# Will this change to a Trainium2 kernel pass its check?

The kernel runs 3 model parts in a row (beit, qwen317, starcoder3) on the 8 cores of one Trainium2 chip. It is written with Tile and Bass and kept as a source tree under src/, which a build step joins into one file. The check builds it, runs it in the instruction-level simulator with the race detector on, and compares the outputs with a reference. The source before the change passes.

## The change

~~~diff
--- a/src/beit/mix.py
+++ b/src/beit/mix.py
@@ -1,10 +1,10 @@
 from src.beit.config import DH, HEADS, TILES
-from src.beit.scores import READ
+from src.beit.scores import READ, done
 from src.common import turn
-from src.common.core import ALU
+from src.common.core import ALU, BF
 from src.common.order import after
 def turn_head(k, n, head):
-    k.pe.wait_ge(k.s[f"r{head}"], 2 * (READ + n + 1))
+    k.pe.wait_ge(k.s[f"r{head}"], done(n))
     turn.transposes(k, 2 * n + head, k["p"][:, n % 2, head, :], TILES)
     turn.copy_out(k, 2 * n + head, k["pt"][:, head, :], TILES, act=head == 1)
 def emit(k, n):
@@ -12,16 +12,19 @@
     pe.wait_ge(k.s["r2"], 2 * (READ + n))
     for head in range(HEADS):
         pe.wait_ge(k.s["tb"], 2 * n + head + 1)
+        e = slice(head * DH, head * DH + DH)
         for r in range(TILES):
-            i = pe.matmul(k.ps[2][:, head * 128 : head * 128 + 128], k["v"][:, r, head * 128 : head * 128 + 128], k["pt"][:, head, r * 128 : r * 128 + 128],
-                          start=r == 0, stop=r == TILES - 1, skip_group_check=True)
+            i = pe.matmul(k.ps[2][:, e], k["pt"][:, head, r * 128 : r * 128 + 128], k["v"][:, r, e], start=r == 0, stop=r == TILES - 1, skip_group_check=True)
     i.then_inc(k.s["a.av"], 1)
-    for head in range(HEADS):
-        mine, ones = (slice(0, DH), slice(DH, 128)) if head == 0 else (slice(DH, 128), slice(0, DH))
-        c = slice(head * 128, head * 128 + 128)
-        after(v.reciprocal(out=k["rec"][mine, 0:128], in_=k.ps[2][ones, c]), k.s["a.av"], n + 1).then_inc(dv, 1)
-    for head in range(HEADS):
-        mine = slice(0, DH) if head == 0 else slice(DH, 128)
-        i = v.tensor_tensor(out=k["mixT"][mine, n % 2, :], in0=k.ps[2][mine, head * 128 : head * 128 + 128], in1=k["rec"][mine, 0:128], op=ALU.mult)
-        after(i, dv, 4 * n + head + 1).then_inc(dv, 1)
+    v.wait_ge(k.s["r0"], done(n))
+    after(v.reciprocal(out=k["rcp"][:, n % 2, :], in_=k["psum"][:, n % 2, :]), k.s["r1"], done(n)).then_inc(dv, 1)
+    v.wait_ge(k.s["a.av"], n + 1)
+    wide = k["rcp"][:, n % 2, :].unsqueeze(2).to_broadcast([128, HEADS, DH])
+    out, ps = (t.rearrange("p (h d) -> p h d", h=HEADS) for t in (k["mixn"][:, n % 2, :], k.ps[2][:, 0:128]))
+    after(v.tensor_tensor(out=out, in0=ps, in1=wide, op=ALU.mult), dv, 2 * n + 1).then_inc(dv, 1)
+def flip(k, n):
+    k.pe.wait_ge(k.s["a.dv"], 2 * n + 2)
+    out = k.ps[2][:].bitcast(BF)[:, 512:640]
+    k.pe.transpose(out, k["mixn"][:, n % 2, :], k["ident"][:]).then_inc(k.s["a.t1"], 1)
+    after(k.act.copy(out=k["mixT"][:, n % 2, :], in_=out), k.s["a.t1"], n + 1).then_inc(k.s["a.me"], 1)
 
--- a/src/beit/oproj.py
+++ b/src/beit/oproj.py
@@ -4,7 +4,7 @@
 def emit(k, n):
     if n == 0:
         stream.need(k, W_O)
-    k.pe.wait_ge(k.s["a.dv"], 4 * n + 4)
+    k.pe.wait_ge(k.s["a.me"], n + 1)
     for h in range(2):
         i = k.pe.matmul(k.ps[2][:, h * 512 : h * 512 + 512], k["mixT"][:, n % 2, :], k["b_wo"][:, h * 512 : h * 512 + 512], start=True, stop=True)
     i.then_inc(k.s["a.op"], 1)
--- a/src/beit/plan.py
+++ b/src/beit/plan.py
@@ -4,14 +4,14 @@
 WEIGHTS = [("b_wqkv", (128, KT, 384), BF), ("b_wo", (128, 1024), BF), ("b_wup", (128, KT, HID), BF), ("b_wdn", (128, KH, 1024), BF)]
 OWNED = [("xo", (128, TILES, 128), BF), ("xb", (128, TILES, 128), F32), ("y0", (128, TILES, 128), BF), ("bl", (128, 128), F32), ("bm", (128, 128), F32)]
 ATTEND = [
-    ("x80", (OWN, 1024), BF), ("xn", (OWN, 1024), BF), ("hs0", (128, KT, OWN), BF), ("hc", (128, KT, T), BF), ("v", (128, TILES, 256), BF),
+    ("x80", (OWN, 1024), BF), ("xn", (OWN, 1024), BF), ("hs0", (128, KT, OWN), BF), ("hc", (128, KT, T), BF), ("v", (128, TILES, 128), BF),
     ("qT", (128, T), BF), ("kT", (128, T), BF), ("pb", (128, HEADS, 1152), BF), ("pt", (128, HEADS, T), BF),
-    ("rec", (128, 128), F32), ("mixT", (128, 2, 128), BF), ("nmax", (128, 2, HEADS), F32),
+    ("psum", (128, 2, HEADS), F32), ("rcp", (128, 2, HEADS), F32), ("mixn", (128, 2, 128), BF), ("mixT", (128, 2, 128), BF), ("nmax", (128, 2, HEADS), F32),
     ("st80", (OWN, 12), F32), ("mv80", (OWN, 2), F32), ("ve80", (OWN, 1), F32), ("rs80", (OWN, 1), F32),
 ]
 FFN = [("fc", (128, 2, KT, 128), BF), ("hid", (128, 2, HID), BF), ("hidT", (128, 2, KH, 128), BF)]
 ARRIVE = [("hr", (128, 2, 8, KT // 2 * OWN), BF)]
-SEMS = ("c.x", "c.xo", "c.pb", "l.dve", "l.pool", "l.pe", "l.act", "q.pe", "q.dve", "q.act", "a.sc", "a.mx", "a.av", "a.dv", "a.op", "o.pl")
+SEMS = ("c.x", "c.xo", "c.pb", "l.dve", "l.pool", "l.pe", "l.act", "q.pe", "q.dve", "q.act", "a.sc", "a.mx", "a.av", "a.dv", "a.t1", "a.me", "a.op", "o.pl")
 FAR = ("x.h0", "x.h1") + tuple(f"x.s{n}" for n in range(TILES)) + tuple(f"x.g{n}" for n in range(TILES)) + ("x.y0",)
 def place(k):
     arena.place(k, WEIGHTS, arena.WA, arena.WB)
--- a/src/beit/qkv.py
+++ b/src/beit/qkv.py
@@ -36,9 +36,7 @@
                           start=False, stop=kt == KT - 1, skip_group_check=True)
         if t >= 3:
             i.then_inc(k.s["q.pe"], 1)
-    dst = k["v"][:].rearrange("p i (a d) -> p i a d", d=64)[:, :, 0:4:3, :]
-    src = k.ps[2][:, 0:640].rearrange("p (i a d) -> p i a d", a=2, d=64)
-    k.act.wait_ge(k.s["c.dve"], 12)
-    after(k.act.copy(out=dst[:, 0:4], in_=src[:, 0:4]), k.s["q.pe"], 3).then_inc(k.s["r2"], 1)
-    after(k.dve.tensor_copy(out=dst[:, 4], in_=src[:, 4]), k.s["q.pe"], 4).then_inc(k.s["r2"], 1)
+    dst, src = k["v"][:].rearrange("p i e -> p (i e)"), k.ps[2]
+    after(k.act.copy(out=dst[:, 0:512], in_=src[:, 0:512]), k.s["q.pe"], 3).then_inc(k.s["r2"], 1)
+    after(k.dve.tensor_copy(out=dst[:, 512:640], in_=src[:, 512:640]), k.s["q.pe"], 4).then_inc(k.s["r2"], 1)
 
--- a/src/beit/scores.py
+++ b/src/beit/scores.py
@@ -1,8 +1,8 @@
-from src.beit.config import DH, HEADS, ORDER, T
+from src.beit.config import DH, ORDER, T
 from src.common.core import ACTF, ALU, AX
 from src.common.order import after
 READ = 2
-def emit(k, n, head):
+def matmul(k, n, head):
     pe, ps, i = k.pe, k.ps[head], ORDER[n]
     e = slice(head * DH, head * DH + DH)
     pe.wait_ge(k.s[f"r{head}"], 2 * (READ + n))
@@ -16,8 +16,11 @@
         pe.matmul(ps[:, a:b], k["qT"][e, i * 128 : i * 128 + 128], k["kT"][e, a:b], start=True, stop=False)
         last = pe.matmul(ps[:, a:b], k["anti"][:], k["pb"][:, head, at + a : at + b], start=False, stop=True)
     last.then_inc(k.s["a.sc"], 1)
+def soft(k, n, head):
     s, m = 2 * n + head, k["nmax"][:, n % 2, head : head + 1]
-    after(k.dve.tensor_reduce(out=m, in_=ps[:, 0:T], axis=AX.X, op=ALU.max, negate=True), k.s["a.sc"], s + 1).then_inc(k.s["a.mx"], 1)
-    i = k.act.activation(out=k["p"][:, n % 2, head, :], in_=ps[:, 0:T], func=ACTF.Exp, bias=m, scale=1.0)
+    after(k.dve.tensor_reduce(out=m, in_=k.ps[head][:, 0:T], axis=AX.X, op=ALU.max, negate=True), k.s["a.sc"], s + 1).then_inc(k.s["a.mx"], 1)
+    i = k.act.activation(out=k["p"][:, n % 2, head, :], in_=k.ps[head][:, 0:T], func=ACTF.Exp, bias=m, scale=1.0, accum_out=k["psum"][:, n % 2, head : head + 1])
     after(i, k.s["a.mx"], s + 1).then_inc(k.s[f"r{head}"], 2)
+def done(n):
+    return 2 * (READ + n + 1)
 
--- a/src/common/consts.py
+++ b/src/common/consts.py
@@ -2,16 +2,15 @@
 from src.common.order import after
 MASKED = -(2.0**100)
 SEMS = ("c.dve", "c.pool")
-DVE_ALL, POOL_ALL = 15, 4
 TABLE = [
     ("ident", (128, 128), BF), ("anti", (128, 128), BF), ("mask", (128, 128), BF), ("same", (128, 16), F32), ("mean8", (128, 128), F32),
-    ("spread", (8, 128), BF), ("ones", (1, 512), BF), ("ones32", (1, 128), F32), ("eps6", (1, 3), F32), ("eps5", (1, 3), F32), ("mhalf", (128, 4), F32), ("ones128", (128, 128), BF),
+    ("spread", (8, 128), BF), ("ones", (1, 512), BF), ("ones32", (1, 128), F32), ("eps6", (1, 3), F32), ("eps5", (1, 3), F32), ("mhalf", (128, 4), F32),
 ]
 def emit(k):
     v, g, dv, pl = k.dve, k.pool, k.s["c.dve"], k.s["c.pool"]
     fills = [(k["ident"][:], 0.0), (k["anti"][:], 0.0), (k["mask"][:], 0.0), (k["spread"][:], 0.0), (k["ones"][:], 1.0), (k["ones32"][:], 1.0),
              (k["mhalf"][:], -0.5), (k["eps6"][:], 0.0), (k["eps6"][:, 1:2], 1e-6), (k["eps5"][:], 0.0), (k["eps5"][:, 1:2], 1e-5),
-             (k["v"][:, :, 64:192], 1.0), (k["ones128"][:], 1.0)]
+             ]
     for n, (ap, value) in enumerate(fills):
         i = v.memset(ap, value)
         (after(i, dv, n) if n in (8, 10) else i).then_inc(dv, 1)
@@ -22,5 +21,5 @@
         after(g.affine_select(out=t, in_=t, compare_op=op, fill=fill, base=base, pattern=pattern, channel_multiplier=1), dv, n + 1).then_inc(pl, 1)
     after(v.tensor_reduce(out=k["same"][:], in_=k["ident"][:].rearrange("p (c t) -> p t c", t=16), axis=AX.X, op=ALU.add), pl, 1).then_inc(dv, 1)
     wide = k["same"][:].unsqueeze(1).to_broadcast([128, 8, 16])
-    after(v.tensor_scalar(out=k["mean8"][:].rearrange("p (c t) -> p c t", t=16), in0=wide, scalar1=0.125, scalar2=None, op0=ALU.mult), dv, 14).then_inc(dv, 1)
+    after(v.tensor_scalar(out=k["mean8"][:].rearrange("p (c t) -> p c t", t=16), in0=wide, scalar1=0.125, scalar2=None, op0=ALU.mult), dv, 12).then_inc(dv, 1)
 
--- a/src/qwen317/mix.py
+++ b/src/qwen317/mix.py
@@ -2,10 +2,16 @@
 from src.common.core import ALU
 from src.common.order import after
 from src.qwen317.config import HEADS
-def emit(k, j, gs, v, g):
+def divide(k, j, gs):
+    v, pn, n = k.dve, k.s["n.pn"], 128 * (j + 1)
+    sem, value = groups.free(gs)
+    after(v.reciprocal(out=k["qrc"][:, j, :], in_=k["qsum"][:, j, :]), k.s[sem], value + 2).then_inc(pn, 1)
+    for h in range(HEADS):
+        i = v.tensor_scalar(out=k["qp"][:, j, h, 0:n], in0=k["qp"][:, j, h, 0:n], scalar1=k["qrc"][:, j, h : h + 1], scalar2=None, op0=ALU.mult)
+        after(i, pn, 3 * j + 1).then_inc(pn, 1)
+def emit(k, j, v, g):
     pe, n = k.pe, j + 1
-    sem, value = groups.free(gs)
-    pe.wait_ge(k.s[sem], value + 2)
+    pe.wait_ge(k.s["n.pn"], 3 * j + 3)
     pe.wait_ge(k.s["tb"], v)
     out = k.ps[3][:].bitcast(k["qp"].dtype)[:, 0 : n * 256]
     for r in range(n):
@@ -17,12 +23,9 @@
     groups.begin(k, g)
     pe.wait_ge(k.s["tb"], v + 1)
     ps = groups.pair(k, g)
-    for at, lhs in ((0, lambda r: k["qv"][:, r, :]), (512, lambda r: k["ones128"][:])):
-        for r in range(n):
-            i = pe.matmul(ps[:, at : at + 256], lhs(r), k["qpt"][:, r * 256 : r * 256 + 256], start=r == 0, stop=r == n - 1)
+    for r in range(n):
+        i = pe.matmul(ps[:, 0:256], k["qraw"][:, r, 384:512], k["qpt"][:, r * 256 : r * 256 + 256], start=r == 0, stop=r == n - 1)
     i.then_inc(k.s["mm"], 1)
-    sem, value = groups.free(g)
-    after(k.dve.reciprocal(out=k["qrec"][:], in_=ps[:, 512:768]), k.s["mm"], g + 1).then_inc(k.s[sem], 1)
-    i = k.dve.tensor_tensor(out=k["qmixT"][:, j, :], in0=ps[:, 0:256], in1=k["qrec"][:], op=ALU.mult)
-    after(i, k.s[sem], value + 1).then_inc(k.s[sem], 1)
+    sem, _ = groups.free(g)
+    after(k.dve.tensor_copy(out=k["qmixT"][:, j, :], in_=ps[:, 0:256]), k.s["mm"], g + 1).then_inc(k.s[sem], 2)
 
--- a/src/qwen317/plan.py
+++ b/src/qwen317/plan.py
@@ -1,15 +1,15 @@
 from src.common import arena
 from src.common.core import BF, F32
 from src.qwen317.config import CHUNKS, HALF, HEADS, HID, KH, KT
-TABLES = [("cos", (128, CHUNKS, 64), BF), ("sin", (128, CHUNKS, 64), BF), ("rot1", (128, CHUNKS, 2, 128), F32), ("rot2", (128, CHUNKS, 2, 128), F32)]
+TABLES = [("cos", (128, CHUNKS, 64), BF), ("sin", (128, CHUNKS, 64), BF), ("rot1", (128, CHUNKS, 384), BF), ("rot2", (128, CHUNKS, 384), BF)]
 OWNED = [("qx2", (128, CHUNKS, 256), F32), ("y1", (128, CHUNKS, 256), BF)]
 ATTEND = [
-    ("qraw", (128, 512), F32), ("qa", (128, 384), F32), ("qb", (128, 384), F32), ("qrow", (128, 384), BF), ("qkT", (128, CHUNKS, 3, 128), BF),
-    ("qv", (128, CHUNKS, 128), BF), ("qpt", (128, 512), BF), ("qmixT", (128, 2, 256), BF),
-    ("qsq", (128, 128), BF), ("qss", (128, CHUNKS, 4), F32), ("qrs", (128, CHUNKS, 4), F32), ("qsc", (128, CHUNKS, 2), F32), ("qnm", (128, CHUNKS, 2), F32), ("qbi", (128, CHUNKS, 2), F32),
+    ("qraw", (128, CHUNKS, 512), BF), ("qa", (128, CHUNKS, 384), BF), ("qb", (128, CHUNKS, 384), BF), ("qrow", (128, CHUNKS, 384), BF), ("qkT", (128, CHUNKS, 3, 128), BF),
+    ("qpt", (128, 512), BF), ("qmixT", (128, 2, 256), BF),
+    ("qsq", (128, 3, 128), BF), ("qsum", (128, CHUNKS, 2), F32), ("qrc", (128, CHUNKS, 2), F32), ("qss", (128, CHUNKS, 4), F32), ("qrs", (128, CHUNKS, 4), F32), ("qsc", (128, CHUNKS, 2), F32), ("qnm", (128, CHUNKS, 2), F32), ("qbi", (128, CHUNKS, 2), F32),
 ]
 FFN = [("qc0", (128, KT, 128), BF), ("qc1", (128, KT, 128), BF), ("qhid", (128, 2, HALF), BF), ("qhidT", (128, 2, KH, 128), BF)]
-SEMS = ("n.cs", "n.rot", "n.act", "n.dv", "n.pl", "n.ex", "n.hid")
+SEMS = ("n.cs", "n.rot", "n.act", "n.dv", "n.pl", "n.ex", "n.pn")
 FAR = ("x.q0", "x.q1", "x.qs0", "x.qs1", "x.qf0", "x.qf1", "x.y1")
 def place(k):
     arena.place(k, ATTEND, arena.WC, arena.WD)
@@ -18,7 +18,6 @@
     arena.place(k, [("q_wdn", (128, KH, 2048), BF)], arena.WA, arena.WB)
     at = arena.place(k, FFN, arena.LIVE + 8 * arena.KIB, arena.END)
     arena.place(k, [("qsil", (128, 2, HALF), F32)], at, arena.END)
-    arena.place(k, [("qrec", (128, 256), F32)], at, arena.END)
     arena.place(k, [("qp", (128, CHUNKS, HEADS, 256), BF)], arena.RSX + 14 * arena.KIB, arena.PART)
     arena.place(k, [(f"qr{j}", (128, 8, 256), BF) for j in range(CHUNKS)], arena.AGX + 10 * arena.KIB, arena.RSX)
     for j, at in ((0, 0), (1, 10)):
--- a/src/qwen317/qkv.py
+++ b/src/qwen317/qkv.py
@@ -3,7 +3,7 @@
 from src.common.order import after
 from src.qwen317.config import DH, EPS, KT, SCALE
 from src.qwen317.plan import W_QKV
-DV, PL = 6, 7
+DV = 7
 def matmul(k, j, g, w):
     unfold.emit(k, k[f"qc{j}"][:], k[f"qr{j}"][:], KT, f"x.q{j}", 16)
     groups.begin(k, g)
@@ -15,46 +15,29 @@
 def rotate(k, j, g):
     v, p, dv, pl, act = k.dve, k.pool, k.s["n.dv"], k.s["n.pl"], k.s["n.act"]
     sem, value = groups.free(g)
-    d0, p0, a0 = DV * j, PL * j, 3 * j
-    if j:
-        k.act.wait_ge(pl, p0)
-        k.act.wait_ge(dv, d0)
-    after(k.act.copy(out=k["qraw"][:], in_=groups.pair(k, g)[:, 0:512]), k.s["mm"], g + 1).then_inc(k.s[sem], 2)
+    d0, a0, ps = DV * j, 3 * j, groups.pair(k, g)
+    raw, qa, qb = k["qraw"][:, j, :], k["qa"][:, j, :], k["qb"][:, j, :]
+    after(k.act.copy(out=raw, in_=ps[:, 0:512]), k.s["mm"], g + 1).then_inc(act, 1)
     for h in range(3):
-        i = k.act.activation(out=k["qsq"][:], in_=k["qraw"][:, h * DH : h * DH + DH], func=ACTF.Square, accum_out=k["qss"][:, j, h : h + 1])
-        after(i, k.s[sem], value + 2) if h == 0 else after(i, act, a0 + h)
-        i.then_inc(act, 1)
-    raw = k["qraw"][:, 0:384].rearrange("p (h s d) -> p h s d", h=3, s=2)
-    qa, qb = (k[t][:].rearrange("p (h s d) -> p h s d", h=3, s=2) for t in ("qa", "qb"))
-    r1, r2 = (k[r][:, j].rearrange("p q (s d) -> p q s d", s=2) for r in ("rot1", "rot2"))
+        i = k.act.activation(out=k["qsq"][:, h, :], in_=ps[:, h * DH : h * DH + DH], func=ACTF.Square, accum_out=k["qss"][:, j, h : h + 1])
+        (after(i, act, a0 + 1) if h == 0 else i).then_inc(*((k.s[sem], 2) if h == 2 else (act, 1)))
     if j == 0:
-        v.wait_ge(k.s["n.rot"], 10)
-    two = [128, 2, 64]
-    wide = k["rot1"][:, j, 0, :].unsqueeze(1).to_broadcast([128, 2, 128])
-    flat = lambda t: k[t][:, 0:256].rearrange("p (h d) -> p h d", h=2)
-    after(v.tensor_tensor(out=flat("qa"), in0=flat("qraw"), in1=wide, op=ALU.mult), k.s[sem], value + 2).then_inc(dv, 1)
+        v.wait_ge(k.s["n.rot"], 18)
+    halves = lambda t: t.rearrange("p (h s d) -> p h s d", h=3, s=2)
+    r2 = k["rot2"][:, j, :].rearrange("p (h s d) -> p h s d", h=3, s=2)
+    after(v.tensor_tensor(out=qa, in0=raw[:, 0:384], in1=k["rot1"][:, j, :], op=ALU.mult), act, a0 + 1).then_inc(dv, 1)
     for s in range(2):
-        v.tensor_tensor(out=qb[:, 0:2, s, :], in0=raw[:, 0:2, 1 - s, :], in1=r2[:, 0, s, :].unsqueeze(1).to_broadcast(two), op=ALU.mult).then_inc(dv, 1)
-    if j:
-        v.wait_ge(k.s["tp"], TURN_ROWS[0] + 1)
-    after(v.tensor_tensor(out=k["qrow"][:, 0:256], in0=k["qa"][:, 0:256], in1=k["qb"][:, 0:256], op=ALU.add), dv, d0 + 3).then_inc(dv, 1)
-    p.wait_ge(k.s[sem], value + 2)
-    p.tensor_tensor(out=k["qa"][:, 256:384], in0=k["qraw"][:, 256:384], in1=k["rot1"][:, j, 1, :], op=ALU.mult).then_inc(pl, 1)
-    for s in range(2):
-        p.tensor_tensor(out=qb[:, 2, s, :], in0=raw[:, 2, 1 - s, :], in1=r2[:, 1, s, :], op=ALU.mult).then_inc(pl, 1)
-    after(p.tensor_tensor(out=k["qa"][:, 256:384], in0=k["qa"][:, 256:384], in1=k["qb"][:, 256:384], op=ALU.add), pl, p0 + 3).then_inc(pl, 1)
-    p.tensor_copy(out=k["qv"][:, j, :], in_=k["qraw"][:, 384:512]).then_inc(pl, 1)
+        v.tensor_tensor(out=halves(qb)[:, :, s, :], in0=halves(raw[:, 0:384])[:, :, 1 - s, :], in1=r2[:, :, s, :], op=ALU.mult).then_inc(dv, 1)
     i = v.tensor_scalar(out=k["qss"][:, j, 0:3], in0=k["qss"][:, j, 0:3], scalar1=1.0 / DH, scalar2=EPS, op0=ALU.mult, op1=ALU.add)
-    after(i, act, a0 + 3).then_inc(dv, 1)
-    after(p.tensor_tensor(out=k["qrs"][:, j, 0:3], in0=k["qss"][:, j, 0:3], in1=k["mhalf"][:, 0:3], op=ALU.pow), dv, d0 + 5).then_inc(pl, 1)
-    if j:
-        p.wait_ge(k.s["tp"], TURN_ROWS[0] + 1)
-    i = p.tensor_scalar(out=k["qrow"][:, 256:384], in0=k["qa"][:, 256:384], scalar1=k["qrs"][:, j, 2:3], scalar2=None, op0=ALU.mult)
-    after(i, pl, p0 + 6).then_inc(pl, 1)
-    after(v.tensor_scalar(out=k["qsc"][:, j, :], in0=k["qrs"][:, j, 0:2], scalar1=SCALE, scalar2=None, op0=ALU.mult), pl, p0 + 6).then_inc(dv, 1)
+    after(i, k.s[sem], value + 2).then_inc(dv, 1)
+    after(p.tensor_tensor(out=k["qrs"][:, j, 0:3], in0=k["qss"][:, j, 0:3], in1=k["mhalf"][:, 0:3], op=ALU.pow), dv, d0 + 4).then_inc(pl, 1)
+    after(v.tensor_tensor(out=k["qrow"][:, j, :], in0=qa, in1=qb, op=ALU.add), dv, d0 + 3).then_inc(dv, 1)
+    v.wait_ge(pl, j + 1)
+    row = k["qrow"][:, j, 256:384]
+    after(v.tensor_scalar(out=row, in0=row, scalar1=k["qrs"][:, j, 2:3], scalar2=None, op0=ALU.mult), dv, d0 + 5).then_inc(dv, 1)
+    v.tensor_scalar(out=k["qsc"][:, j, :], in0=k["qrs"][:, j, 0:2], scalar1=SCALE, scalar2=None, op0=ALU.mult).then_inc(dv, 1)
 def turn_rows(k, j, v):
-    k.pe.wait_ge(k.s["n.dv"], DV * j + 4)
-    k.pe.wait_ge(k.s["n.pl"], PL * j + 7)
-    turn.emit(k, v, k["qkT"][:, j].rearrange("p h t -> p (h t)"), k["qrow"][:], 3)
+    k.pe.wait_ge(k.s["n.dv"], DV * j + 6)
+    turn.emit(k, v, k["qkT"][:, j].rearrange("p h t -> p (h t)"), k["qrow"][:, j, :], 3)
 TURN_ROWS = (15, 16)
 
--- a/src/qwen317/scores.py
+++ b/src/qwen317/scores.py
@@ -17,6 +17,7 @@
     after(k.dve.tensor_tensor(out=k["qbi"][:, j, :], in0=k["qnm"][:, j, :], in1=k["qsc"][:, j, :], op=ALU.mult), k.s["n.ex"], 2 * j + 1).then_inc(k.s["n.ex"], 1)
     sem, _ = groups.free(g)
     for h in range(HEADS):
-        i = k.act.activation(out=k["qp"][:, j, h, 0:n], in_=ps[:, h * 256 : h * 256 + n], func=ACTF.Exp, bias=k["qbi"][:, j, h : h + 1], scale=k["qsc"][:, j, h : h + 1])
+        i = k.act.activation(out=k["qp"][:, j, h, 0:n], in_=ps[:, h * 256 : h * 256 + n], func=ACTF.Exp, bias=k["qbi"][:, j, h : h + 1], scale=k["qsc"][:, j, h : h + 1],
+                             accum_out=k["qsum"][:, j, h : h + 1])
         after(i, k.s["n.ex"], 2 * j + 2).then_inc(k.s[sem], 1)
 
--- a/src/qwen317/tables.py
+++ b/src/qwen317/tables.py
@@ -7,13 +7,15 @@
     g, rot = k.pool, k.s["n.rot"]
     g.wait_ge(k.s["n.cs"], 32)
     g.wait_ge(k.s["c.act"], 1)
-    gain = k["gqk"][:].rearrange("p (q s d) -> p q s d", q=2, s=2)
     for j in range(CHUNKS):
-        r1, r2 = (k[r][:, j].rearrange("p q (s d) -> p q s d", s=2) for r in ("rot1", "rot2"))
-        cos, sin = (k[c][:, j, :].unsqueeze(1).to_broadcast([128, 2, 64]) for c in ("cos", "sin"))
-        for s in range(2):
-            g.tensor_tensor(out=r1[:, :, s, :], in0=gain[:, :, s, :], in1=cos, op=ALU.mult).then_inc(rot, 1)
-            g.tensor_tensor(out=r2[:, :, s, :], in0=gain[:, :, 1 - s, :], in1=sin, op=ALU.mult).then_inc(rot, 1)
-        g.wait_ge(rot, 5 * j + 4)
+        r1, r2 = (k[r][:, j, :].rearrange("p (h s d) -> p h s d", h=3, s=2) for r in ("rot1", "rot2"))
+        for heads, at in (((0, 2), 0), ((2, 3), 128)):
+            n = heads[1] - heads[0]
+            cos, sin = (k[c][:, j, :].unsqueeze(1).to_broadcast([128, n, 64]) for c in ("cos", "sin"))
+            for s in range(2):
+                gain = lambda half: k["gqk"][:, at + half * 64 : at + half * 64 + 64].unsqueeze(1).to_broadcast([128, n, 64])
+                g.tensor_tensor(out=r1[:, slice(*heads), s, :], in0=gain(s), in1=cos, op=ALU.mult).then_inc(rot, 1)
+                g.tensor_tensor(out=r2[:, slice(*heads), s, :], in0=gain(1 - s), in1=sin, op=ALU.mult).then_inc(rot, 1)
+        g.wait_ge(rot, 9 * j + 8)
         g.tensor_scalar(out=r2[:, :, 0, :], in0=r2[:, :, 0, :], scalar1=-1.0, scalar2=None, op0=ALU.mult).then_inc(rot, 1)
 
--- a/src/schedule.py
+++ b/src/schedule.py
@@ -34,16 +34,27 @@
     for name, count in arrived + sent:
         k.pool.wait_ge(k.s[name], 16 * count)
 def beit_layer(k):
-    scores.emit(k, 0, 0)
-    scores.emit(k, 0, 1)
+    for head in range(2):
+        scores.matmul(k, 0, head)
+        scores.soft(k, 0, head)
     k.pe.wait_ge(k.s["c.act"], 1)
     for n in range(5):
-        for head in range(2):
-            if n < 4:
-                scores.emit(k, n + 1, head)
-            mix.turn_head(k, n, head)
+        if n < 4:
+            scores.matmul(k, n + 1, 0)
+        if n:
+            mix.flip(k, n - 1)
+        if n < 4:
+            scores.soft(k, n + 1, 0)
+        mix.turn_head(k, n, 0)
+        if n:
+            oproj.emit(k, n - 1)
+        mix.turn_head(k, n, 1)
+        if n < 4:
+            scores.matmul(k, n + 1, 1)
+            scores.soft(k, n + 1, 1)
         mix.emit(k, n)
-        oproj.emit(k, n)
+    mix.flip(k, 4)
+    oproj.emit(k, 4)
     for n in range(5):
         unit_mid(k, n, n, 1 + n // 2)
     up.emit(k, 0, 0)
@@ -81,10 +92,12 @@
         q_qkv.turn_rows(k, j, q_qkv.TURN_ROWS[j])
     q_scores.emit(k, 0, 12, q_qkv.TURN_ROWS[0])
     q_scores.emit(k, 1, 13, q_qkv.TURN_ROWS[1])
-    q_mix.emit(k, 0, 12, 17, 14)
+    q_mix.divide(k, 0, 12)
+    q_mix.emit(k, 0, 17, 14)
     q_oproj.emit(k, 0, 0, 14, 15, 10)
     q_oproj.emit(k, 0, 1, 14, 16, 11)
-    q_mix.emit(k, 1, 13, 18, 17)
+    q_mix.divide(k, 1, 13)
+    q_mix.emit(k, 1, 18, 17)
     q_oproj.emit(k, 1, 0, 17, 18, 12)
     q_oproj.emit(k, 1, 1, 17, 19, 13)
     for j, (u, sends) in enumerate(((10, 5), (11, 4))):
~~~

## Review

The change rewrites semaphore counts, tile sizes and engine orders in the beit and qwen317 attention paths. Where do the beit and qwen317 stages stand in src/schedule.py?

~~~text
$ cat -n src/schedule.py | sed -n '1,80p'
1	from src import setup
2	from src.beit import ln_in, mid, mix, oproj, out, plan as beit, qkv, scores, down, up
3	from src.common import arena, stream, vectors
4	from src.qwen317 import down as q_down, gate_up, ln_in as q_in, mid as q_mid, mix as q_mix, oproj as q_oproj, out as q_out
5	from src.qwen317 import plan as qwen, qkv as q_qkv, scores as q_scores, tables
6	from src.starcoder3 import down as s_down, ln_in as s_in, out as s_out, plan as star, up as s_up
7	def run(k):
8	    nc = k.nc
9	    with arena.slab(nc):
10	        setup.place(k)
11	        setup.semaphores(k)
12	        with k.tc.tile_critical(name="stack"):
13	            body(k)
14	        for n, name in enumerate(("y0", "y1", "y2")):
15	            nc.sync.dma_start(out=k.outs[n][:, :], in_=k.dram[name][:, :])
16	def body(k):
17	    setup.loads(k)
18	    first = stream.issue(k, 0, beit.loads(k) + qwen.loads(k))
19	    first = stream.issue(k, first, qwen.loads_ffn(k, [("a.op", 5), ("hs0", 16), ("hs1", 16)], [("mm", 10)]))
20	    stream.issue(k, first, star.loads(k, [("mm", 20)], [("mm", 24)]))
21	    setup.constants(k)
22	    ln_in.emit(k)
23	    ln_in.unfold(k)
24	    qkv.open_rows(k)
25	    qkv.emit(k)
26	    vectors.head_gains(k)
27	    mid.prepare(k)
28	    tables.emit(k)
29	    beit_layer(k)
30	    qwen_layer(k)
31	    star_layer(k)
32	    arrived = [("x.y0", 5), ("x.y1", 4), ("x.y2", 6)]
33	    sent = [("ys", 15), ("hs0", 7), ("hs1", 6)] + [(f"ls{n}", 6) for n in range(4)]
34	    for name, count in arrived + sent:
35	        k.pool.wait_ge(k.s[name], 16 * count)
36	def beit_layer(k):
37	    scores.emit(k, 0, 0)
38	    scores.emit(k, 0, 1)
39	    k.pe.wait_ge(k.s["c.act"], 1)
40	    for n in range(5):
41	        for head in range(2):
42	            if n < 4:
43	                scores.emit(k, n + 1, head)
44	            mix.turn_head(k, n, head)
45	        mix.emit(k, n)
46	        oproj.emit(k, n)
47	    for n in range(5):
48	        unit_mid(k, n, n, 1 + n // 2)
49	    up.emit(k, 0, 0)
50	    up.emit(k, 1, 1)
51	    up.turn_hidden(k, 0, 0, 10)
52	    down.emit(k, 0, 2, 10, 5)
53	    up.turn_hidden(k, 1, 1, 11)
54	    down.emit(k, 1, 3, 11, 6)
55	    up.emit(k, 2, 4)
56	    up.emit(k, 3, 5)
57	    up.turn_hidden(k, 2, 4, 12)
58	    down.emit(k, 2, 6, 12, 7)
59	    up.turn_hidden(k, 3, 5, 13)
60	    down.emit(k, 3, 7, 13, 8)
61	    up.emit(k, 4, 8)
62	    up.turn_hidden(k, 4, 8, 14)
63	    down.emit(k, 4, 9, 14, 9)
64	    for j, (u, sends) in enumerate(((5, 3), (6, 4))):
65	        out.total(k, j, u, True)
66	        out.collect(k, j, u)
67	        q_in.stats(k, j, u)
68	        q_in.mean(k, j, u)
69	        q_in.gather(k, j, u, sends)
70	    for n in range(2, 5):
71	        out.total(k, n, 5 + n, False)
72	        out.collect(k, n, 5 + n)
73	def unit_mid(k, n, u, sends):
74	    mid.total(k, n, u)
75	    mid.mean(k, n, u)
76	    mid.gather(k, n, u, sends)
77	def qwen_layer(k):
78	    for j in range(2):
79	        q_qkv.matmul(k, j, 10 + j, 5 + j)
80	        q_qkv.rotate(k, j, 10 + j)
~~~

What is emitted after the beit layer, and what surrounds q_mix.emit?

~~~text
$ cat -n src/schedule.py | sed -n '81,128p'
81	        q_qkv.turn_rows(k, j, q_qkv.TURN_ROWS[j])
82	    q_scores.emit(k, 0, 12, q_qkv.TURN_ROWS[0])
83	    q_scores.emit(k, 1, 13, q_qkv.TURN_ROWS[1])
84	    q_mix.emit(k, 0, 12, 17, 14)
85	    q_oproj.emit(k, 0, 0, 14, 15, 10)
86	    q_oproj.emit(k, 0, 1, 14, 16, 11)
87	    q_mix.emit(k, 1, 13, 18, 17)
88	    q_oproj.emit(k, 1, 0, 17, 18, 12)
89	    q_oproj.emit(k, 1, 1, 17, 19, 13)
90	    for j, (u, sends) in enumerate(((10, 5), (11, 4))):
91	        q_mid.total(k, j, u)
92	        q_mid.mean(k, j, u)
93	        q_mid.gather(k, j, u, sends)
94	    gate_up.rows(k, 0)
95	    gate_up.rows(k, 1)
96	    gate_up.emit(k, 0, 0, 20, 7)
97	    gate_up.emit(k, 0, 1, 21, 7)
98	    gate_up.turn_hidden(k, 0, 0, 20, 19)
99	    gate_up.emit(k, 1, 0, 22, 8)
100	    gate_up.turn_hidden(k, 0, 1, 21, 20)
101	    gate_up.emit(k, 1, 1, 23, 8)
102	    q_down.emit(k, 0, 0, 24, 20, 14)
103	    q_down.emit(k, 0, 1, 25, 20, 15)
104	    gate_up.turn_hidden(k, 1, 0, 22, 21)
105	    gate_up.turn_hidden(k, 1, 1, 23, 22)
106	    q_down.emit(k, 1, 0, 26, 22, 16)
107	    q_down.emit(k, 1, 1, 27, 22, 17)
108	    for j, (u, sends) in enumerate(((12, 6), (13, 5))):
109	        q_out.total(k, j, u)
110	        q_out.collect(k, j, u)
111	        s_in.stats(k, j, u)
112	        s_in.mean(k, j, u)
113	        s_in.gather(k, j, u, sends)
114	def star_layer(k):
115	    s_up.rows(k, 0)
116	    s_up.rows(k, 1)
117	    s_up.emit(k, 0, 28, 9)
118	    s_up.emit(k, 1, 29, 10)
119	    s_up.turn_hidden(k, 0, 0, 28, 23)
120	    s_up.turn_hidden(k, 0, 1, 28, 24)
121	    for h in range(3):
122	        s_down.emit(k, 0, h, 30 + h, 24, 18 + h)
123	    s_up.turn_hidden(k, 1, 0, 29, 25)
124	    s_up.turn_hidden(k, 1, 1, 29, 26)
125	    for h in range(3):
126	        s_down.emit(k, 1, h, 33 + h, 26, 21 + h)
127	    s_out.emit(k, 0, 14)
128	    s_out.emit(k, 1, 15)
~~~

The schedule calls q_mix.emit at line 84 between q_scores and q_oproj and at line 87 between the q_oproj calls for 0 and for 1, and line 19 of src/schedule.py loads weights after a.op 5. Which regions hold ATTEND, FFN and qp?

~~~text
$ cat -n src/qwen317/plan.py | sed -n '1,43p'
1	from src.common import arena
2	from src.common.core import BF, F32
3	from src.qwen317.config import CHUNKS, HALF, HEADS, HID, KH, KT
4	TABLES = [("cos", (128, CHUNKS, 64), BF), ("sin", (128, CHUNKS, 64), BF), ("rot1", (128, CHUNKS, 2, 128), F32), ("rot2", (128, CHUNKS, 2, 128), F32)]
5	OWNED = [("qx2", (128, CHUNKS, 256), F32), ("y1", (128, CHUNKS, 256), BF)]
6	ATTEND = [
7	    ("qraw", (128, 512), F32), ("qa", (128, 384), F32), ("qb", (128, 384), F32), ("qrow", (128, 384), BF), ("qkT", (128, CHUNKS, 3, 128), BF),
8	    ("qv", (128, CHUNKS, 128), BF), ("qpt", (128, 512), BF), ("qmixT", (128, 2, 256), BF),
9	    ("qsq", (128, 128), BF), ("qss", (128, CHUNKS, 4), F32), ("qrs", (128, CHUNKS, 4), F32), ("qsc", (128, CHUNKS, 2), F32), ("qnm", (128, CHUNKS, 2), F32), ("qbi", (128, CHUNKS, 2), F32),
10	]
11	FFN = [("qc0", (128, KT, 128), BF), ("qc1", (128, KT, 128), BF), ("qhid", (128, 2, HALF), BF), ("qhidT", (128, 2, KH, 128), BF)]
12	SEMS = ("n.cs", "n.rot", "n.act", "n.dv", "n.pl", "n.ex", "n.hid")
13	FAR = ("x.q0", "x.q1", "x.qs0", "x.qs1", "x.qf0", "x.qf1", "x.y1")
14	def place(k):
15	    arena.place(k, ATTEND, arena.WC, arena.WD)
16	    arena.place(k, [("q_wqkv", (128, KT, 512), BF), ("q_wo", (128, HEADS, 2048), BF)], arena.WB, arena.WC)
17	    arena.place(k, [("q_wg", (128, KT, HID), BF), ("q_wu", (128, KT, HID), BF)], arena.WD, arena.OWN)
18	    arena.place(k, [("q_wdn", (128, KH, 2048), BF)], arena.WA, arena.WB)
19	    at = arena.place(k, FFN, arena.LIVE + 8 * arena.KIB, arena.END)
20	    arena.place(k, [("qsil", (128, 2, HALF), F32)], at, arena.END)
21	    arena.place(k, [("qrec", (128, 256), F32)], at, arena.END)
22	    arena.place(k, [("qp", (128, CHUNKS, HEADS, 256), BF)], arena.RSX + 14 * arena.KIB, arena.PART)
23	    arena.place(k, [(f"qr{j}", (128, 8, 256), BF) for j in range(CHUNKS)], arena.AGX + 10 * arena.KIB, arena.RSX)
24	    for j, at in ((0, 0), (1, 10)):
25	        arena.place(k, [(f"qs{j}", (128, 8, 256), BF)], arena.RSX + at * arena.KIB, arena.PART)
26	def loads(k):
27	    i, out, at = k.ins, [], 0
28	    for name, w in (("q", 256), ("k", 128), ("v", 128)):
29	        src = i["qwen317_w_" + name].rearrange("(k p) n -> p k n", p=128)
30	        out += [(k["q_wqkv"][:, a : a + 8, at : at + w], src[:, a : a + 8, :], None) for a in (0, 8)]
31	        at += w
32	    src = i["qwen317_w_o"].rearrange("(k p) n -> p k n", p=128)
33	    out += [(k["q_wo"][:, :, a : a + 1024], src[:, :, a : a + 1024], None) for a in (0, 1024)]
34	    return out
35	def loads_ffn(k, attended, finished):
36	    i, out = k.ins, []
37	    for a in range(0, KT, 4):
38	        for dst, name in (("q_wg", "gate"), ("q_wu", "up")):
39	            src = i["qwen317_w_" + name].rearrange("(k p) n -> p k n", p=128)
40	            out.append((k[dst][:, a : a + 4, :], src[:, a : a + 4, :], attended if not out else None))
41	    src = i["qwen317_w_down"].rearrange("(k p) n -> p k n", p=128)
42	    return out + [(k["q_wdn"][:, :, a : a + 512], src[:, :, a : a + 512], finished if a == 0 else None) for a in range(0, 2048, 512)]
43	W_QKV, W_O, W_GU, W_DN, W_END = range(8, 14), range(14, 16), range(16, 24), range(24, 28), 28
~~~

The regions are named through src/common/arena.py. What are the offsets of WA, WB, WC, WD, LIVE, END, RSX, PART and AGX?

~~~text
$ cat -n src/common/arena.py | sed -n '1,35p'
1	from concourse import mybir
2	from src.common.core import BF, F32
3	KIB = 1024
4	CONST = 16512
5	WA = CONST + 18 * KIB
6	WB = WA + 24 * KIB
7	WC = WB + 24 * KIB
8	WD = WC + 12 * KIB
9	OWN = WD + 48 * KIB
10	AGX = OWN + 15 * KIB
11	RSX = AGX + 18 * KIB
12	PART = RSX + 16 * KIB
13	LIVE = PART + 8 * KIB
14	END = CONST + 207 * KIB
15	def size(shape, dtype):
16	    n = 4 if dtype == F32 else 2
17	    for d in shape[1:]:
18	        n *= d
19	    return n
20	def place(k, table, at, limit):
21	    for name, shape, dtype in table:
22	        k.t[name] = k.nc.alloc_sbuf_tensor_at(name, list(shape), dtype, offset=at)
23	        at += -(-size(shape, dtype) // 32) * 32
24	        assert at <= limit, (name, at, limit)
25	    return at
26	def banks(k):
27	    k.ps = [k.nc.alloc_psum_tensor(f"pair{p}", [128, 1024], F32) for p in range(4)]
28	def turn_bank(k, n):
29	    return k.ps[3][:].bitcast(BF)[:, 0:n]
30	def own_bank(k, a, b):
31	    return k.ps[3][:, 512 + a : 512 + b]
32	def own_rows(k, a, b):
33	    return k.ps[3][:].bitcast(BF)[:, 1024 + a : 1024 + b]
34	def slab(nc):
35	    return nc.sbuf_tensor("arena", [128, END - CONST], mybir.dt.uint8)
~~~

The regions are given: ATTEND of qwen317 lies from WC to WD, 12 KiB apart in src/common/arena.py line 8. Open hazards: counts on c.dve, tp and tb counts, bank ps[3] while turning, ps[2] shared by flip, oproj and mix, and missing qrow waits. How does src/common/turn.py count tb and tp?

~~~text
$ cat -n src/common/turn.py | sed -n '1,15p'
1	from src.common import arena
2	from src.common.order import after
3	def transposes(k, v, src, blocks):
4	    k.pe.wait_ge(k.s["tb"], v)
5	    out = arena.turn_bank(k, blocks * 128)
6	    for b in range(blocks):
7	        i = k.pe.transpose(out[:, b * 128 : b * 128 + 128], src[:, b * 128 : b * 128 + 128], k["ident"][:])
8	    i.then_inc(k.s["tp"], 1)
9	def copy_out(k, v, dst, blocks, act=False):
10	    out = arena.turn_bank(k, blocks * 128)
11	    i = k.act.copy(out=dst, in_=out) if act else k.dve.tensor_copy(out=dst, in_=out)
12	    after(i, k.s["tp"], v + 1).then_inc(k.s["tb"], 1)
13	def emit(k, v, dst, src, blocks):
14	    transposes(k, v, src, blocks)
15	    copy_out(k, v, dst, blocks)
~~~

What reads ps[2] in src/beit/oproj.py, and which count of r2 is awaited?

~~~text
$ cat -n src/beit/oproj.py | sed -n '1,12p'
1	from src.beit.plan import W_O
2	from src.beit.scores import READ
3	from src.common import parts, stream
4	def emit(k, n):
5	    if n == 0:
6	        stream.need(k, W_O)
7	    k.pe.wait_ge(k.s["a.dv"], 4 * n + 4)
8	    for h in range(2):
9	        i = k.pe.matmul(k.ps[2][:, h * 512 : h * 512 + 512], k["mixT"][:, n % 2, :], k["b_wo"][:, h * 512 : h * 512 + 512], start=True, stop=True)
10	    i.then_inc(k.s["a.op"], 1)
11	    parts.pack(k, k.ps[2], ("a.op", n + 1), "r2", n)
12	    parts.send(k, ("r2", 2 * (READ + n + 1)), n, k[f"bs{n}"][:], f"x.s{n}")
~~~

For the copies out of the projection banks in src/beit/qkv.py the change drops ACT's wait on c.dve. What does src/beit/qkv.py increment, and where does q.pe reach 3 and 4?

~~~text
$ cat -n src/beit/qkv.py | sed -n '1,43p'
1	from src.beit.config import CUT, KT, SCALE, T, TILES
2	from src.beit.plan import W_QKV
3	from src.common import stream
4	from src.common.order import after
5	def open_rows(k):
6	    k.pe.wait_ge(k.s["c.row"], 16 * 7)
7	    for n, row in enumerate(("row_beit_b_q", "row_beit_b_k")):
8	        k.pe.wait_ge(k.s[f"r{n}"], 2)
9	        for a, b, at in ((0, CUT, 0), (CUT, T, 512)):
10	            k.pe.matmul(k.ps[n][:, at : at + b - a], k[row][:], k["ones"][:, 0 : b - a], start=True, stop=False)
11	    k.pe.wait_ge(k.s["r2"], 2)
12	    row = k["row_beit_b_v"][:].unsqueeze(1)
13	    k.pe.matmul(k.ps[2][:, 0:512], k["ones"][:, 0:128], row.to_broadcast([1, 4, 128]), start=True, stop=False, skip_group_check=True)
14	    k.pe.matmul(k.ps[2][:, 512:640], k["ones"][:, 0:128], k["row_beit_b_v"][:], start=True, stop=False, skip_group_check=True)
15	def unfolded(kt):
16	    return ("q.act", kt // 4 + 1) if kt % 4 == 2 else ("q.dve", kt - (kt + 1) // 4 + 1)
17	def emit(k):
18	    pe = k.pe
19	    for load in W_QKV[0:2]:
20	        stream.need(k, load)
21	    for kt in range(KT):
22	        sem, value = unfolded(kt)
23	        pe.wait_ge(k.s[sem], value)
24	        for n in range(2):
25	            for a, b, at in ((0, CUT, 0), (CUT, T, 512)):
26	                i = pe.matmul(k.ps[n][:, at : at + b - a], k["b_wqkv"][:, kt, n * 128 : n * 128 + 128], k["hc"][:, kt, a:b], start=False, stop=kt == KT - 1)
27	            if kt == KT - 1:
28	                i.then_inc(k.s["q.pe"], 1)
29	    for n, (a, b, at) in enumerate(((0, CUT, 0), (CUT, T, 512))):
30	        after(k.act.mul(k["qT"][:, a:b], k.ps[0][:, at : at + b - a], SCALE), k.s["q.pe"], 1).then_inc(k.s["r0"], 1)
31	        after(k.dve.tensor_copy(out=k["kT"][:, a:b], in_=k.ps[1][:, at : at + b - a]), k.s["q.pe"], 2).then_inc(k.s["r1"], 1)
32	    stream.need(k, W_QKV[2])
33	    for t in range(TILES):
34	        for kt in range(KT):
35	            i = pe.matmul(k.ps[2][:, t * 128 : t * 128 + 128], k["hc"][:, kt, t * 128 : t * 128 + 128], k["b_wqkv"][:, kt, 256:384],
36	                          start=False, stop=kt == KT - 1, skip_group_check=True)
37	        if t >= 3:
38	            i.then_inc(k.s["q.pe"], 1)
39	    dst = k["v"][:].rearrange("p i (a d) -> p i a d", d=64)[:, :, 0:4:3, :]
40	    src = k.ps[2][:, 0:640].rearrange("p (i a d) -> p i a d", a=2, d=64)
41	    k.act.wait_ge(k.s["c.dve"], 12)
42	    after(k.act.copy(out=dst[:, 0:4], in_=src[:, 0:4]), k.s["q.pe"], 3).then_inc(k.s["r2"], 1)
43	    after(k.dve.tensor_copy(out=dst[:, 4], in_=src[:, 4]), k.s["q.pe"], 4).then_inc(k.s["r2"], 1)
~~~

q.pe 3 covers v tiles 0 to 3, q.pe 4 tile 4, r2 starts at 2 and reaches 4, oproj.emit packs through parts.pack. Which engines run that pack in src/common/parts.py, and for what do they wait?

~~~text
$ grep -rnE '^.*(def|for|return|wait|i = |after|sem|READ|base|dma|PARTS|if |copy).*$' src/common/parts.py
3:from src.common.order import PARTS, after
4:TABLE = [("part", (128, PARTS, 1024), BF)]
5:def pack(k, ps, ready, release, q):
6:    for eng, copy, a in ((k.act, k.act.copy, 0), (k.dve, k.dve.tensor_copy, 512)):
7:        if q >= PARTS:
8:            eng.wait_ge(k.s[f"ls{q % PARTS}"], 16 * (q // PARTS))
9:        i = copy(out=k["part"][:, q % PARTS, a : a + 512], in_=ps[:, a : a + 512])
10:        after(i, k.s[ready[0]], ready[1]).then_inc(k.s[release], 1)
11:def send(k, filled, q, slots, recv):
12:    k.pool.wait_ge(k.s[filled[0]], filled[1])
13:    exchange.scatter(k, slots, k["part"][:, q % PARTS, :], recv, f"ls{q % PARTS}")
~~~

The grep on src/common/parts.py gives pack and send. Which semaphore and value does groups.free give for a group, and which bank does groups.pair give?

~~~text
$ cat -n src/common/groups.py | sed -n '1,16p'
1	from src.common.order import RING, after
2	USED = 7
3	def pair(k, g):
4	    return k.ps[g % 3]
5	def free(g):
6	    return RING[g % 3], 2 * (USED + g // 3)
7	def begin(k, g):
8	    sem, value = free(g)
9	    k.pe.wait_ge(k.s[sem], value)
10	def tokens(k, outs, lhs, rhs, kt, first=True):
11	    for i in range(kt):
12	        for n, out in enumerate(outs):
13	            last = k.pe.matmul(out, lhs(i), rhs(i, n), start=first and i == 0, stop=i == kt - 1)
14	    last.then_inc(k.s["mm"], 1)
15	def add_row(k, out, row):
16	    k.pe.matmul(out, k["ones"][:, 0:128], row, start=True, stop=False)
~~~

groups.free gives 2*(7+g//3), and pack runs on ACT and DVE and waits for ls once q reaches PARTS. Does after put its wait on the instruction or in front of it, and how is the ring set in src/common/order.py?

~~~text
$ cat -n src/common/order.py | sed -n '1,13p'
1	GE = "sem-ge"
2	RING = ("r0", "r1", "r2")
3	PARTS = 4
4	SHARED = RING + ("mm", "tp", "tb", "uf", "ow.pe", "ow.dv", "ow.pl") + tuple(f"ls{n}" for n in range(PARTS)) + ("hs0", "hs1")
5	def alloc(k, names):
6	    for n in names:
7	        k.s[n] = k.tc.alloc_semaphore(n.replace(".", "_"))
8	def alloc_far(k, names):
9	    for n in names:
10	        k.s[n] = k.tc.alloc_semaphore(n.replace(".", "_"), fresh=True)
11	def after(inst, sem, value):
12	    inst.wait_op(sem, value, GE)
13	    return inst
~~~

order.py shows after puts the wait on the instruction, RING is r0 to r2 and PARTS is 4. The qwen317 mix now releases with one increment of 2. What does src/qwen317/oproj.py wait for before it reads qmixT?

~~~text
$ cat -n src/qwen317/oproj.py | sed -n '1,16p'
1	from src.common import groups, parts, stream
2	from src.qwen317.config import HEADS
3	from src.qwen317.plan import W_O
4	def emit(k, j, h, gm, g, q):
5	    if j == 0 and h == 0:
6	        for load in W_O:
7	            stream.need(k, load)
8	    sem, value = groups.free(gm)
9	    k.pe.wait_ge(k.s[sem], value + 2)
10	    groups.begin(k, g)
11	    ps = groups.pair(k, g)
12	    groups.tokens(k, [ps[:, 0:512], ps[:, 512:1024]], lambda i: k["qmixT"][:, j, i * 128 : i * 128 + 128],
13	                  lambda i, n: k["q_wo"][:, i, h * 1024 + n * 512 : h * 1024 + n * 512 + 512], HEADS)
14	    sem, value = groups.free(g)
15	    parts.pack(k, ps, ("mm", g + 1), sem, q)
16	    parts.send(k, (sem, value + 2), q, k[f"qs{j}"][:, :, h * 128 : h * 128 + 128], f"x.qs{j}")
~~~

qwen oproj waits for value + 2 of the mix group. The new squares and exps use accum_out, the square at h = 1 without a wait. Do lines 33 to 53 of src/beit/ln_in.py use a later ACT increment for earlier writes?

~~~text
$ cat -n src/beit/ln_in.py | sed -n '33,53p'
33	        i.then_inc(k.s["l.pe"], 1)
34	    for b in range(4):
35	        g, a = k["gT"][:, b : b + 1], k["gT"][:, 8 + b : 9 + b]
36	        i = v.tensor_scalar(out=k["hs0"][:, b, :], in0=k.ps[3][:].bitcast(BF)[:, b * OWN : b * OWN + OWN], scalar1=g, scalar2=a, op0=ALU.mult, op1=ALU.add)
37	        after(i, k.s["l.pe"], 1).then_inc(dv, 1)
38	    k.act.wait_ge(k.s["c.gT"], 1)
39	    for b in range(4):
40	        g, a = k["gT"][:, 4 + b : 5 + b], k["gT"][:, 12 + b : 13 + b]
41	        i = k.act.activation(out=k["hs0"][:, 4 + b, :], in_=k.ps[3][:].bitcast(BF)[:, 1024 + b * OWN : 1024 + b * OWN + OWN], func=ACTF.Identity, bias=a, scale=g)
42	        after(i, k.s["l.pe"], 2).then_inc(k.s["l.act"], 1)
43	    for n, (sem, count) in enumerate((("l.dve", 10), ("l.act", 4))):
44	        k.pool.wait_ge(k.s[sem], count)
45	        exchange.gather(k, k["hr"][:, n], k["hs0"][:, n * 4 : n * 4 + 4, :].rearrange("p k m -> p (k m)"), f"x.h{n}", f"hs{n}")
46	def unfold(k):
47	    for kt in range(KT):
48	        src = k["hr"][:, kt // 4].rearrange("p r (k i t) -> p k i r t", k=4, i=TILES)[:, kt % 4]
49	        dst = k["hc"][:, kt, :].rearrange("p (i r t) -> p i r t", i=TILES, r=8)
50	        if kt % 4 == 2:
51	            after(k.act.copy(out=dst, in_=src), k.s[f"x.h{kt // 4}"], 16).then_inc(k.s["q.act"], 1)
52	        else:
53	            after(k.dve.tensor_copy(out=dst, in_=src), k.s[f"x.h{kt // 4}"], 16).then_inc(k.s["q.dve"], 1)
~~~

The lines of src/beit/ln_in.py did not show an earlier ACT write covered by a later increment. That order for the squares stays open. Every other traced hazard has a wait or a sufficient count. Does the changed kernel pass?

## Verdict

1. The change normalises beit by row sums, flips mixn on PE, delays oproj, keeps qwen317 rows per j and divides qp before its transposes.
2. Bank ps[2]: mix.emit waits r2 2*(READ+n), filled by both halves of pack(n-1) for n above 0 and by the two copies into v for n = 0. The multiply waits a.av, flip waits a.dv 2n+2, ACT's copy waits a.t1 and oproj waits a.me, so each engine enters after the last.
3. psum[n%2]: ACT's copy in flip(n) stands ahead of exp(n+2) and waits on PE, which waited for a.dv 2n+2, so the reciprocal has read. mixn and mixT reuse is ordered through a.av and a.t1.
4. Engine order: each wait in the beit loop is met by an instruction emitted earlier, so no cycle was found.
5. c.dve: two memsets go, and mean8 waits for 11+1=12. ACT's lost wait is covered by q.pe 3, since PE waited on q.dve after the memsets.
6. Memory: ATTEND of qwen317 takes 2048+4*1536+2*1024+768+7*32=11232 of 12288 bytes. Its last reads precede mm 20, for which the star loads wait.
7. Counts: rot 18, DV 7 with turn wait 6, n.pn 3 per j, and mix release +2 match their waits.
8. Open: one increment of sem after three squares must also cover the first two qss columns. bf16 rounding and the semaphore limit were not measured. None of these outweighs the closed hazards.

Forecast: passes.

## The check

~~~text
tile_stack_beit_qwen317_starcoder3.py: 44 modules, 1163 lines
Relative error of output 0 in the simulator: 3.349e-03
Relative error of output 1 in the simulator: 4.796e-03
Relative error of output 2 in the simulator: 5.375e-03
1 passed
~~~

## What the pass rests on

The changed kernel passed, with relative errors up to 5.375e-03. What remains unshown is which wait carries it. Does flip's count on a.dv guard the transpose against DVE's multiply, so that lowering it to the reciprocal's increment makes the check fail?

flip(n) waits for a.dv 2n+2, the increment of DVE's multiply, which writes mixn[n%2] and reads columns 0 to 127 of ps[2]. PE then reads mixn and writes columns 256 to 319 of the same bank. At 2n+1 only the reciprocal is awaited. The score matmul in front of flip waits for r0 of an exp whose own wait was met by a DVE maximum emitted before that multiply, so it likely adds no order, and PE and DVE should collide on mixn or on the bank.

~~~diff
--- a/src/beit/mix.py
+++ b/src/beit/mix.py
@@ -23,7 +23,7 @@
     out, ps = (t.rearrange("p (h d) -> p h d", h=HEADS) for t in (k["mixn"][:, n % 2, :], k.ps[2][:, 0:128]))
     after(v.tensor_tensor(out=out, in0=ps, in1=wide, op=ALU.mult), dv, 2 * n + 1).then_inc(dv, 1)
 def flip(k, n):
-    k.pe.wait_ge(k.s["a.dv"], 2 * n + 2)
+    k.pe.wait_ge(k.s["a.dv"], 2 * n + 1)
     out = k.ps[2][:].bitcast(BF)[:, 512:640]
     k.pe.transpose(out, k["mixn"][:, n % 2, :], k["ident"][:]).then_inc(k.s["a.t1"], 1)
     after(k.act.copy(out=k["mixT"][:, n % 2, :], in_=out), k.s["a.t1"], n + 1).then_inc(k.s["a.me"], 1)
~~~

The check should fail: PE's transpose in flip against DVE's multiply in mix.emit, named either on mixn or as a conflict on the first bank of ps[2].

~~~text
tile_stack_beit_qwen317_starcoder3.py: 44 modules, 1163 lines
E   concourse.bass_interp.WorkerRaceCondition: Worker process crashed during simulation: 1 (exit code 1), 2 (exit code 1), 3 (exit code 1), 4 (exit code 1), 5 (exit code 1), 6 (exit code 1), 7 (exit code 1), 8 (exit code 1)
E   Worker 1 raised bass_rust.PsumBankConflict: PSUM bank conflict (core 0): DVE READ(pair2) and the earlier PE WRITE(pair2) both use PSUM bank 4, partitions 0-31, and nothing orders them: the earlier instruction is PE instruction #137 and engine DVE is only synchronized with PE instructions through #132. Two engines may not access one 2048-byte PSUM bank within the same 32-partition quadrant at the same time, reads included and whether or not their bytes overlap (here partitions 0-127 on PE and 0-127 on DVE): the bank is one single-ported RAM per partition and the hardware does not arbitrate. On trn2 the NEFF runs to completion and NRT reports TRAINIUM_NC_ERROR_TYPE_PSUM_COLLISION (NRT_EXEC_COMPLETED_WITH_ERR, code 1004), a colliding read can return corrupted data and a colliding Activation or DVE write is mostly dropped; measured for every pairing of a PE write, an Activation read or write and a DVE read or write in one block, clean across quadrants and across banks. Order the two with a semaphore wait, or put them on different banks. (neuron-cc's scheduler fences such pairs, in a 
E   Prior Instruction I-625 :  PE Matmult wait:S[a_dv]>=1 out=[dt.bfloat16@pair2_set+512:[[2048, 128], [1, 128]]] in=[dt.bfloat16@timed_kernel/ident_94_set:[[128, 128], [1, 128]], dt.bfloat16@timed_kernel/mixn_161_set:[[256, 128], [1, 128]]] start_tensor_calc=True stop_tensor_calc=True is_transpose=True tile_size=(128, 128) tile_position=(0, 0)  update:S[a_t1]++1 layer=timed_kernel
E   Current Instruction I-618 : DVE TensorTensor wait:S[a_dv]>=1 out=[dt.bfloat16@timed_kernel/mixn_161_set:[[256, 128], [1, 128]]] in=[dt.float32@pair2_set:[[1024, 128], [1, 128]], dt.float32@timed_kernel/rcp_160_set:[[4, 128], [1, 2], [0, 64]]] op=AluOpType.mult  update:S[a_dv]++1 layer=timed_kernel
E   Prior WRITE AP: PhysicalAccessPattern(ap=[[2048, 128], [1, 128]], offset=512, dtype=dt.bfloat16, dynamic_ap_info=None, memref='pair2', memsetref='pair2_set', shape_register=None, bass_ap=None)
E   Current READ AP: PhysicalAccessPattern(ap=[[1024, 128], [1, 128]], offset=0, dtype=dt.float32, dynamic_ap_info=None, memref='pair2', memsetref='pair2_set', shape_register=None, bass_ap=None)
E   Prior Instruction Traceback:
E     File "test_sim_stack_beit_qwen317_starcoder3.py", line 1161, in test_tile_stack_beit_qwen317_starcoder3
E       _rtest()
E     File "test_sim_stack_beit_qwen317_starcoder3.py", line 867, in test_tile_stack_beit_qwen317_starcoder3
E       _ret = tile_stack_beit_qwen317_starcoder3_kernel(tc, ins, outs)
E     File "src/main.py:12, in tile_stack_beit_qwen317_starcoder3_kernel
E       schedule__run(common_core__Core(tc, ins, outs))
E     File "src/schedule.py:13, in schedule__run
E       schedule__body(k)
E     File "src/schedule.py:29, in schedule__body
E       schedule__beit_layer(k)
E     File "src/schedule.py:45, in schedule__beit_layer
E       beit_mix__flip(k, n - 1)
E     File "src/beit/mix.py:28, in beit_mix__flip
E       k.pe.transpose(out, k["mixn"][:, n % 2, :], k["ident"][:]).then_inc(k.s["a.t1"], 1)
E   Current Instruction Traceback:
E     File "test_sim_stack_beit_qwen317_starcoder3.py", line 1161, in test_tile_stack_beit_qwen317_starcoder3
E       _rtest()
E     File "test_sim_stack_beit_qwen317_starcoder3.py", line 867, in test_tile_stack_beit_qwen317_starcoder3
E       _ret = tile_stack_beit_qwen317_starcoder3_kernel(tc, ins, outs)
E     File "src/main.py:12, in tile_stack_beit_qwen317_starcoder3_kernel
E       schedule__run(common_core__Core(tc, ins, outs))
E     File "src/schedule.py:13, in schedule__run
E       schedule__body(k)
E     File "src/schedule.py:29, in schedule__body
E       schedule__beit_layer(k)
E     File "src/schedule.py:55, in schedule__beit_layer
E       beit_mix__emit(k, n)
E     File "src/beit/mix.py:24, in beit_mix__emit
E       common_order__after(v.tensor_tensor(out=out, in0=ps, in1=wide, op=common_core__ALU.mult), dv, 2 * n + 1).then_inc(dv, 1)
E   (The other workers' errors are in this exception's `raised`, and on stderr.)
1 failed
~~~

## Why

In src/beit/mix.py, flip(n) waits for a.dv 2n+2, the increment of DVE's multiply, which reads columns 0 to 127 of ps[2] and writes mixn. PE then transposes mixn into columns 256 to 319 of ps[2], in the same bank. With the wait lowered to 2n+1, the reciprocal's count, transpose and multiply both waited for a_dv>=1, and worker 1 raised PsumBankConflict: DVE's read of pair2 and PE's earlier write, with nothing ordering them. The runs isolate this count, not the waits on a.t1, a.me or r2, the qwen317 counts or the memory placement.

In beit, PE's first write to ps[2] after the DVE multiplies of mix.emit waited for the last multiply's a.dv count before the change (4n+4 in oproj) and in the passing version (2n+2 in flip); one count lower in flip failed.

Read before the verdict: src/schedule.py:1-80, src/schedule.py:81-128, src/qwen317/plan.py:1-43, src/common/arena.py:1-35, src/common/turn.py:1-15, src/beit/oproj.py:1-12, src/beit/qkv.py:1-43, src/common/groups.py:1-16, src/common/order.py:1-13, src/qwen317/oproj.py:1-16, src/beit/ln_in.py:33-53.
